# Will this change to a Trainium2 kernel pass its check?

The kernel runs 3 model parts in a row (gemma, jetmoe, whisper) on the 8 cores of one Trainium2 chip. It is written with Tile and Bass and kept as a source tree under src/, which a build step joins into one file. The check builds it, runs it in the instruction-level simulator with the race detector on, and compares the outputs with a reference. The source before the change passes.

## The change

~~~diff
--- a/src/common/order.py
+++ b/src/common/order.py
@@ -35,15 +35,12 @@
     def __init__(self, k, units, needs):
         self.k, self.units, self.needs = k, units, needs
         self.evacuate, self.pending = None, ""
-        self.loads = []
-    def run(self, names, load=True):
+    def run(self, names):
         for name in names.split():
             assert not self.pending or not self.needs(name, self.pending), (name, self.pending)
             after = self.units.pop(name)()
             self.settle()
             self.evacuate, self.pending = after, name
-            if self.loads and load:
-                self.k.stream.behind([self.loads.pop(0)], self.k.last)
     def settle(self):
         if self.evacuate:
             self.evacuate()
--- a/src/jetmoe/dispatch.py
+++ b/src/jetmoe/dispatch.py
@@ -28,10 +28,11 @@
     return SUMS.one(k.bank[k.map.banks("gathered") :], j)
 def gather_tile(k, b):
     for j in range(ND):
-        k.nc.tensor.matmul(
+        last = k.nc.tensor.matmul(
             gather_place(k, j), x_blocks(k, b)[:, j, :], k.pick[:, b, :],
             start=b == 0 and j % PER_BANK == 0, stop=b == TB - 1, skip_group_check=True,
         )
+    return last
 def slot_scales_prepare(k, b):
     parts = [part[:, b : b + 1] for part in k.rs_parts]
     split(k.nc, *parts, k.rstd[:, b : b + 1])
@@ -42,9 +43,10 @@
 def slot_scales(k, b):
     out = slot_scales_place(k)
     for n in range(2):
-        k.nc.tensor.matmul(
+        last = k.nc.tensor.matmul(
             out, k.rs_wide[b][:, n], k.pick[:, b, :], start=False, stop=(b, n) == (TB - 1, 1), skip_group_check=True
         )
+    return last
 def take_slot_scales(k):
     return copy(k.nc, DVE, k.slot_rstd[:], slot_scales_place(k))
 def evacuate_gathered(k, numbers):
--- a/src/jetmoe/order.py
+++ b/src/jetmoe/order.py
@@ -75,8 +75,9 @@
         slot_scales(k, earlier)
     last_bank(k)
     k.tc.mark_branch_hint_location(FALL_BACK, "LikelyTaken", [PE, DVE, POOL])
-    gather_tile(k, TB - 1)
+    last = gather_tile(k, TB - 1)
     keep_own_rows(k, TB - 1)
+    return last
 def last_scale(k):
     sum_squares(k, TB - 1)
     scale_tile(k, TB - 1)
--- a/src/jetmoe/routed.py
+++ b/src/jetmoe/routed.py
@@ -44,20 +44,23 @@
 def head(banks):
     return [(j, f) for b in range(banks) for j in range(HEAD) for f in range(PER_BANK * b, min(PER_BANK * (b + 1), NF))]
 def gate_projection(k, p):
-    cut, rows, wait = 6 * PER_BANK, HEAD + 1, k.nc.tensor.wait_ge
-    order = head(6) + [(HEAD, f) for f in range(cut)]
+    cut, rows, wait = 6 * PER_BANK, HEAD + 2, k.nc.tensor.wait_ge
+    order = head(6) + [(j, f) for j in range(HEAD, rows) for f in range(cut)]
     for fs in (range(cut, NF - 1), (NF - 1,)):
         order += [(j, f) for j in range(rows) for f in fs]
     order += [(j, f) for j in range(rows, ND) for f in range(NF)]
+    def last_tile():
+        for _ in shared_products(k, TB - 1):
+            pass
+        k.last_shared.then_inc(p.tile3, 1)
+    def scale_slots():
+        slot_scales(k, TB - 1).then_inc(p.slots, 1)
     def turn_all():
-        slot_scales(k, TB - 1)
         wait(p.tile3, 3)
         shared_turn(k).then_inc(p.tile3, 1)
-    for _ in shared_products(k, TB - 1):
-        pass
-    k.last_shared.then_inc(p.tile3, 1)
-    before = {(HEAD, 0): turn_all, (0, cut): lambda: wait(p.slots, 1), (0, NF - 1): lambda: wait(p.tile3, 5)}
-    Projection(k, p, 0).run(order, before)
+        wait(p.slots, 2)
+    before = {(HEAD, 0): last_tile, (HEAD + 1, 0): scale_slots, (0, cut): turn_all}
+    Projection(k, p, 0).run(order, before | {(0, NF - 1): lambda: wait(p.tile3, 5)})
 def gate_banks():
     for b in range(N_BANKS):
         yield b, slice(PER_BANK * b, min(PER_BANK * (b + 1), NF))
@@ -68,7 +71,7 @@
     for b, fs in gate_banks():
         n = fs.stop - fs.start
         src, sg, scale = SUMS.of_bank(k.bank[b], n), k.sg[:, fs, :], slot_scale(k, n)
-        waits = [(p.slots, 1), (p.filled, b + 1)]
+        waits = [(p.slots, 2), (p.filled, b + 1)]
         step(nc.vector, waits, lambda: nc.vector.tensor_tensor(sg, src, scale, mult), p.scaled)
         step(nc.scalar, [(p.scaled, b + 1)], lambda: nc.scalar.activation(sg, sg, AF.Silu), p.gated)
     for b, fs in gate_banks():
@@ -90,7 +93,7 @@
         gate_projection(k, p)
         shared_activate(k, TB - 1, p.tile3)
         step(nc.scalar, [(p.tile3, 4)], lambda: take_turned(k), p.tile3)
-        step(nc.vector, [(p.tile3, 4)], lambda: take_slot_scales(k), p.slots)
+        step(nc.vector, [(p.slots, 1)], lambda: take_slot_scales(k), p.slots)
         activate_gate(k, p)
 def up_section(k, p):
     freed = {(0, PER_BANK * b): lambda b=b: k.nc.tensor.wait_ge(p.scaled, b + 1) for b in range(N_BANKS)}
--- a/src/schedule.py
+++ b/src/schedule.py
@@ -16,10 +16,9 @@
 )
 from src.jetmoe.plan import place_gates, place_x as place_x_jetmoe
 from src.whisper.config import D as D_WHISPER
-from src.whisper.loads import load_first, load_qkv
+from src.whisper.loads import load_first, load_rest
 from src.whisper.order import (
-    before_x, cross_half, early_units, first_norm, first_residual, late_keys, mlp_half as whisper_mlp, queries,
-    self_attention,
+    before_x, cross_half, early_units, first_norm, first_residual, mlp_half as whisper_mlp, queries, self_attention,
 )
 from src.whisper.plan import open_exchange, place_first, place_late, place_middle, place_small, place_x
 def gemma(g, j):
@@ -61,12 +60,11 @@
     registers(j)
     sum_parts(g, 3)
     share_tile(j, 1, lambda: share(g, 3, "z"))
+    take_tile(j, 2)
     output_columns(g, 3)
-    take_tile(j, 2)
     scale_tile(j, 2)
     share_tile(j, 2, lambda: hand_on(3))
-    feed(j, 10, g.ex_out.last_send)
-    last_tile(j)
+    feed(j, 10, last_tile(j))
     for t in range(NT):
         store_gemma(g, t)
     end_gemma(g)
@@ -94,10 +92,9 @@
     for i in range(len(BATCHES)):
         finish_batch(j, i, hand_on)
         if i == 1:
-            load_qkv(w, j.ex.last_send)
+            load_rest(w, j.ex.last_send)
     early_units(w, "K01 K10 T20 T21 K11")
     end(j)
-    late_keys(w)
 def whisper(j, w):
     open_exchange(w)
     place_small(w)
--- a/src/whisper/layer_norm.py
+++ b/src/whisper/layer_norm.py
@@ -7,7 +7,7 @@
     nc, tile = k.nc, k.map.tile
     st = tile("keep", "ln1_st", [T, 3, 6], F32)
     for n, (lo, hi) in enumerate(CHUNKS):
-        arrived = nc.vector.bn_stats(out=st[:, n, :], in_=k.x[:, lo:hi])
+        nc.vector.bn_stats(out=st[:, n, :], in_=k.x[:, lo:hi])
     mv = tile("keep", "ln1_mv", [T, 2], F32)
     nc.vector.bn_aggr(out=mv[:], in_=st[:])
     rstd = tile("keep", "ln1_rstd", [T, 1], F32)
@@ -16,7 +16,6 @@
         nc.vector.tensor_scalar(
             out=k.xn[:, cols], in0=k.x[:, cols], scalar1=mv[:, 0:1], scalar2=rstd[:], op0=ALU.subtract, op1=ALU.mult
         )
-    return arrived
 def ln1_transpose(k):
     pt = k.map.bank("hT", [P, 6, T], BF16)
     pt2 = k.map.bank("hT", [P, 4, T], BF16, turn=1)
--- a/src/whisper/loads.py
+++ b/src/whisper/loads.py
@@ -1,5 +1,4 @@
-from src.common.stream import Load, as_row, by_partition, by_tile, whole
-from src.whisper.config import NK, NM
+from src.common.stream import Load, as_row, by_partition, by_tile, in_steps, whole
 def vectors(k):
     first = [(k.rowsA[n : n + 1], s) for n, s in enumerate(("g_a", "b_a"))]
     first += [(k.b_qkv[:, n], "b_" + s) for n, s in enumerate("qkv")] + [(k.b_ck[:], "b_ck")]
@@ -14,27 +13,20 @@
 def load_first(k):
     keys = [mem(k, 0), *halves(k.w_ck, by_partition(k.ins["w_ck"])), mem(k, 1), mem(k, 2)]
     k.stream.section("whisper_first", [vectors(k)[0], *keys])
-def load_qkv(k, after):
-    w_qkv = [whole(w, by_partition(k.ins["w_" + s])) for w, s in zip(k.w_qkv, "qkv")]
-    k.stream.section("whisper_qkv", [*w_qkv, mem(k, 3)], after=after)
-def load_second(k, after):
-    wo = k.ins["w_o"][:, :].rearrange("(i r) c -> r i c", r=320)
-    mid = k.ins["w_o"][:, :].rearrange("(i r) c -> i r c", r=320)[:, 128:192].rearrange("i (s q) c -> i s (q c)", q=2)
-    full = Load([k.w_oO], [(k.w_oO[:, 0::2], wo[0:128]), (k.w_oO[:, 1::2], wo[192:320])])
-    middle = Load([k.w_oC], [(k.w_oC[:].rearrange("p q c -> p (q c)"), mid)])
-    up_bias = Load([k.b_up], [(k.b_up[:], as_row(k.ins["b_up"]))])
-    k.stream.section("whisper_second", [vectors(k)[1], full, middle, up_bias], after=after, window=(3, 3))
-def middle_loads(k):
-    w_cq = whole(k.w_cq, by_partition(k.ins["w_cq"]))
-    groups = [mem(k, 4), w_cq, mem(k, 5)], halves(k.w_cv, by_partition(k.ins["w_cv"]))
-    return [[piece for load in group for piece in load.pieces] for group in groups]
-def late_loads(k):
+def load_rest(k, after):
     ins = k.ins
-    wco = ins["w_co"][:, :].rearrange("(i r) c -> r i c", r=320)
-    wup = by_partition(ins["w_up"])
-    wd = by_partition(ins["w_down"])
-    co = [(k.w_coO[:, 0::2], wco[0:128]), (k.w_coO[:, 1::2], wco[192:320]), (k.w_coC[:], wco[128:192])]
-    up = [(k.w_up[:, a : a + 1], wup[:, a : a + 1]) for a in range(NK)]
-    down = [(k.w_down[:, m, lo : lo + 640], wd[:, m, lo : lo + 640]) for m in range(NM) for lo in (0, 640)]
-    return co + up + down
+    def by_pair(name):
+        return ins[name][:, :].rearrange("(i r) c -> r i c", r=320)
+    def outer(tile, name):
+        rows = by_pair(name)
+        return Load([tile], [(tile[:, 0::2], rows[0:128]), (tile[:, 1::2], rows[192:320])])
+    w_qkv = [whole(w, by_partition(ins["w_" + s])) for w, s in zip(k.w_qkv, "qkv")]
+    middle = ins["w_o"][:, :].rearrange("(i r) c -> i r c", r=320)[:, 128:192].rearrange("i (s q) c -> i s (q c)", q=2)
+    w_o = [outer(k.w_oO, "w_o"), Load([k.w_oC], [(k.w_oC[:].rearrange("p q c -> p (q c)"), middle)])]
+    w_cv = halves(k.w_cv, by_partition(ins["w_cv"]))
+    w_co = [outer(k.w_coO, "w_co"), Load([k.w_coC], [(k.w_coC[:], by_pair("w_co")[128:192])])]
+    up_bias = Load([k.b_up], [(k.b_up[:], as_row(ins["b_up"]))])
+    mlp = [in_steps(k.w_up, by_partition(ins["w_up"]), 2), in_steps(k.w_down, by_partition(ins["w_down"]), 1)]
+    loads = [*w_qkv, mem(k, 3), vectors(k)[1], mem(k, 4), mem(k, 5), *w_o, whole(k.w_cq, by_partition(ins["w_cq"]))]
+    k.stream.section("whisper_rest", [*loads, *w_cv, *w_co, up_bias, *mlp], after=after)
 
--- a/src/whisper/order.py
+++ b/src/whisper/order.py
@@ -9,7 +9,6 @@
 )
 from src.whisper.cross_kv import kv_units, reads, swap_k, swap_v
 from src.whisper.layer_norm import ln1_normalize, ln1_transpose
-from src.whisper.loads import late_loads, load_second, middle_loads
 from src.whisper.mlp import (
     down, exchange_partials, final_residual, fold_up, gather_output, mlp, reduce_columns, store,
 )
@@ -23,18 +22,14 @@
     constants(k)
     core_registers(k)
     k.bg = Background(k, kv_units(k), reads)
-    k.late = late_loads(k)
-    k.middle = middle_loads(k)
     feature_columns(k, k.rowsA, k.lnA, k.map.bank("ln_rows", [P, NK, 2]))()
     qkv_bias(k)
 def early_units(k, names):
     k.bg.run(names)
     k.bg.settle()
-def late_keys(k):
-    k.stream.behind([piece for pieces in k.middle for piece in pieces], k.last)
 def first_norm(k):
     k.mem_banks, k.kv_banks = "memT", "kv"
-    load_second(k, ln1_normalize(k))
+    ln1_normalize(k)
     k.warm(3, 4)
     ln1_transpose(k)
     k.warm(4, 4)
@@ -47,7 +42,6 @@
     project_qkv(k, 2)
 def self_attention(k):
     run = k.bg.run
-    k.bg.loads += k.late
     self_transposes(k)
     run("K20 T30 T31")
     self_scores(k, 0)
@@ -89,15 +83,15 @@
     spread_cq(k)
     bg.run("V10 V11 V20")
     cross_q(k)
-    bg.run("V21", load=False)
+    bg.run("V21")
     swap_cq(k)
     cross_q_tiles(k)
     bg.settle()
     swap_v(k, 0, 3)
     k.kv_banks = "kv_last"
     k.res2 = residual(k, "residual2", k.x1f, 5, 2, "res2", more=6)
-def value(k, f, load=True):
-    k.bg.run("V%d0 V%d1" % (f, f), load=load)
+def value(k, f):
+    k.bg.run("V%d0 V%d1" % (f, f))
     k.bg.settle()
     swap_v(k, f, f + 1)
 def scores(k):
@@ -108,9 +102,9 @@
     cross_scores(k, 1)
     cross_softmax(k, 1)
     k.nc.scalar.preload_act_table_set("gelu_apprx_tanh_and_others")
-    value(k, 4, load=False)
+    value(k, 4)
     cross_norm(k, 0)
-    value(k, 5, load=False)
+    value(k, 5)
 def mix(k):
     for j, g in ((0, 0), (1, 0), (0, 1), (1, 1)):
         cross_transpose(k, j, g)
@@ -126,7 +120,6 @@
     fold_up(k, (0, 1, 2))
     co_projection(k, lambda: k.warm(2, 3))
     fold_up(k, (3, 4))
-    k.stream.behind(k.bg.loads, k.sums_sent)
     final_residual(k)
     k.warm(4, 6)
 def cross_half(k):
~~~

## Review

The change moves Whisper loads into one section, reorders the routed gate projection with a new slots count, and shifts take_tile and feed in the schedule. What does src/jetmoe/routed.py hold before the change: who waits on slots and tile3, and in which order?

~~~text
$ cat -n src/jetmoe/routed.py | sed -n '1,80p'
1	from src.common.ring import Blocks, Signals
2	from src.common.steps import critical, step
3	from src.common.types import AF, ALU, P
4	from src.jetmoe.config import (
5	    BLOCKS_PER_PIECE, CAP, HEAD, ND, NF, N_BANKS, N_GROUPS, N_PIECES, ONCE, PER_BANK, SUMS, TB,
6	)
7	from src.jetmoe.dispatch import slot_scales, take_slot_scales
8	from src.jetmoe.shared import shared_activate, shared_products, shared_turn, take_turned
9	class Pipeline:
10	    def __init__(self, k):
11	        for name in ("started", "descending", "tile3", "slots", "scaled", "gated", "weighed", "upped", "filled", "summed", "sent"):
12	            setattr(self, name, k.sems.one(name))
13	        for name in ("full", "cut", "turned", "rows"):
14	            setattr(self, name, k.sems.many(name, N_GROUPS))
15	        self.freed = k.ring.freed
16	        self.signal = Signals()
17	def slots_matmul(k, out, lhsT, rhs, first, **how):
18	    if first:
19	        return k.nc.tensor.matmul(out, lhsT, rhs, skip_group_check=True, **how)
20	    reg = k.shape_reg
21	    return k.nc.tensor.matmul(
22	        out.shape_from_register(reg), lhsT, rhs.shape_from_register(reg), skip_group_check=True, **how
23	    )
24	class Projection:
25	    def __init__(self, k, p, phase):
26	        self.k, self.p, self.phase = k, p, phase
27	        self.blocks = Blocks(k.ring, k.nc.tensor, phase * N_PIECES, N_PIECES, BLOCKS_PER_PIECE)
28	    def run(self, order, before=()):
29	        k, p, phase = self.k, self.p, self.phase
30	        before = dict(before)
31	        for j, f in order:
32	            w = self.blocks.at(j * NF + f, P)
33	            before.pop((j, f), lambda: None)()
34	            b, slot = divmod(f, PER_BANK)
35	            mm = slots_matmul(
36	                k, SUMS.one(k.bank, f), w, k.hT[:, j, :],
37	                first=j == 0, start=j == 0 and slot == 0, stop=j == ND - 1,
38	            )
39	            sems = [p.started] if (phase, j, f) == (1, 0, 0) else []
40	            if j == ND - 1 and (slot == PER_BANK - 1 or f == NF - 1):
41	                sems.append(p.filled)
42	            p.signal(mm, *sems, *self.blocks.used(j * NF + f))
43	        assert not before
44	def head(banks):
45	    return [(j, f) for b in range(banks) for j in range(HEAD) for f in range(PER_BANK * b, min(PER_BANK * (b + 1), NF))]
46	def gate_projection(k, p):
47	    cut, rows, wait = 6 * PER_BANK, HEAD + 1, k.nc.tensor.wait_ge
48	    order = head(6) + [(HEAD, f) for f in range(cut)]
49	    for fs in (range(cut, NF - 1), (NF - 1,)):
50	        order += [(j, f) for j in range(rows) for f in fs]
51	    order += [(j, f) for j in range(rows, ND) for f in range(NF)]
52	    def turn_all():
53	        slot_scales(k, TB - 1)
54	        wait(p.tile3, 3)
55	        shared_turn(k).then_inc(p.tile3, 1)
56	    for _ in shared_products(k, TB - 1):
57	        pass
58	    k.last_shared.then_inc(p.tile3, 1)
59	    before = {(HEAD, 0): turn_all, (0, cut): lambda: wait(p.slots, 1), (0, NF - 1): lambda: wait(p.tile3, 5)}
60	    Projection(k, p, 0).run(order, before)
61	def gate_banks():
62	    for b in range(N_BANKS):
63	        yield b, slice(PER_BANK * b, min(PER_BANK * (b + 1), NF))
64	def slot_scale(k, n):
65	    return k.slot_rstd[:].rearrange("p (f s) -> p f s", f=1).to_broadcast([P, n, CAP])
66	def activate_gate(k, p):
67	    nc, mult = k.nc, ALU.mult
68	    for b, fs in gate_banks():
69	        n = fs.stop - fs.start
70	        src, sg, scale = SUMS.of_bank(k.bank[b], n), k.sg[:, fs, :], slot_scale(k, n)
71	        waits = [(p.slots, 1), (p.filled, b + 1)]
72	        step(nc.vector, waits, lambda: nc.vector.tensor_tensor(sg, src, scale, mult), p.scaled)
73	        step(nc.scalar, [(p.scaled, b + 1)], lambda: nc.scalar.activation(sg, sg, AF.Silu), p.gated)
74	    for b, fs in gate_banks():
75	        sg, scale = k.sg[:, fs, :], slot_scale(k, fs.stop - fs.start)
76	        step(nc.vector, [(p.gated, b + 1)], lambda: nc.vector.tensor_tensor(sg, sg, scale, mult), p.weighed)
77	def multiply_up(k, p):
78	    for b, fs in gate_banks():
79	        src, dst, sg = SUMS.of_bank(k.bank[b], fs.stop - fs.start), k.hid[:, fs, :], k.sg[:, fs, :]
80	        waits = [(p.weighed, b + 1), (p.filled, N_BANKS + b + 1)]
~~~

The old order puts the shared products before the projection; slots is waited at 1 on PE and DVE, tile3 reaches 5 by steps. The new order holds HEAD + 2 rows open before the last banks. How does the rest of the file order sections?

~~~text
$ cat -n src/jetmoe/routed.py | sed -n '80,150p'
80	        waits = [(p.weighed, b + 1), (p.filled, N_BANKS + b + 1)]
81	        step(k.nc.vector, waits, lambda: k.nc.vector.tensor_tensor(dst, src, sg, ALU.mult), p.upped)
82	def gate_section(k, p):
83	    nc = k.nc
84	    slots = k.ring.holding(0, N_PIECES)
85	    used = [k.hsT, *k.hs, k.sg_shared, k.rstd, k.const.ident, k.sg, k.hT, k.slot_rstd, *k.bank]
86	    used += [k.rs_wide[-1], k.pick, k.ws, k.x_main, k.x_rest]
87	    with critical(k, "gate", {(p.tile3, 5): used + slots}):
88	        k.shape_reg = nc.tensor.shape_register(0)
89	        nc.tensor.move_shape([k.shape_reg], [[(1, k.n_slots)]])
90	        gate_projection(k, p)
91	        shared_activate(k, TB - 1, p.tile3)
92	        step(nc.scalar, [(p.tile3, 4)], lambda: take_turned(k), p.tile3)
93	        step(nc.vector, [(p.tile3, 4)], lambda: take_slot_scales(k), p.slots)
94	        activate_gate(k, p)
95	def up_section(k, p):
96	    freed = {(0, PER_BANK * b): lambda b=b: k.nc.tensor.wait_ge(p.scaled, b + 1) for b in range(N_BANKS)}
97	    slots, once = k.ring.holding(N_PIECES + ONCE, 2 * N_PIECES), k.ring.holding(N_PIECES, N_PIECES + ONCE)
98	    done = {(p.started, 1): [k.hid, *k.bank, *slots], (p.upped, N_BANKS): [k.sg, k.hT, *once]}
99	    with critical(k, "up", done):
100	        Projection(k, p, 1).run(head(N_BANKS) + [(j, f) for j in range(HEAD, ND) for f in range(NF)], freed)
101	        multiply_up(k, p)
~~~

routed.py imports Blocks and Signals from src/common/ring.py. How do Blocks.at and Blocks.used turn a block number into a wait and a freed count, and must used come in order?

~~~text
$ cat -n src/common/ring.py | sed -n '1,80p'
1	from dataclasses import dataclass
2	@dataclass
3	class Feed:
4	    ring: "Ring"
5	    first: int
6	    sources: list
7	    def listed(self):
8	        return self.ring.holding(self.first, self.first + len(self.sources))
9	    def load(self, sync):
10	        ring = self.ring
11	        for i, (src, shape) in enumerate(self.sources, self.first):
12	            slot, turn = ring.place(i)
13	            if turn:
14	                sync.wait_ge(ring.freed, ring.before(i) + 1)
15	            size = 1
16	            for extent in shape:
17	                size *= extent
18	            dst = ring.slots[slot][:, 0:size]
19	            if len(shape) == 2:
20	                dst = dst.rearrange("p (a d) -> p a d", a=shape[0])
21	            sync.dma_start(out=dst, in_=src).then_inc(ring.fed[slot], 16)
22	class Ring:
23	    def __init__(self, sems, count, once=0):
24	        self.count, self.first, self.slots = count, count + once, []
25	        self.fed = sems.many("fed", count + once)
26	        self.freed = sems.one("freed")
27	    def place(self, i):
28	        if i < self.first:
29	            return i, 0
30	        turn, slot = divmod(i - self.first, self.count)
31	        return slot, turn + 1
32	    def before(self, i):
33	        slot, turn = self.place(i)
34	        return slot if turn == 1 else i - self.count
35	    def holding(self, first, end):
36	        return [self.slots[n] for n in dict.fromkeys(self.place(i)[0] for i in range(first, end))]
37	    def feed(self, first, sources):
38	        return Feed(self, first, sources)
39	    def take(self, engine, i):
40	        slot, turn = self.place(i)
41	        engine.wait_ge(self.fed[slot], 16 * (turn + 1))
42	        return self.slots[slot]
43	class Signals:
44	    def __init__(self):
45	        self.owed = []
46	    def __call__(self, instruction, *sems):
47	        queue = [*self.owed, *sems]
48	        if queue:
49	            instruction.then_inc(queue[0], 1)
50	        self.owed = queue[1:]
51	class Blocks:
52	    def __init__(self, ring, engine, first, count, per_piece):
53	        self.ring, self.engine, self.first, self.per_piece = ring, engine, first, per_piece
54	        self.left, self.pieces = [per_piece] * count, []
55	    def at(self, n, width):
56	        i, at = divmod(n, self.per_piece)
57	        while len(self.pieces) <= i:
58	            self.pieces.append(self.ring.take(self.engine, self.first + len(self.pieces)))
59	        return self.pieces[i][:, at * width : (at + 1) * width]
60	    def used(self, n):
61	        i = n // self.per_piece
62	        self.left[i] -= 1
63	        return [] if self.left[i] else [self.ring.freed]
~~~

Feed.load turns a load into a wait on the count of freed pieces that Ring.before gives (ring.py 14), so pieces freed out of order or a ring that holds too few pieces decide the ring hazard. What values have HEAD, NF, ND, PER_BANK, BLOCKS_PER_PIECE, ONCE and the ring count in src?

~~~text
$ grep -rnE '^(from|import)|=|lambda' src/jetmoe/config.py
1:from src.common.matmul import Accumulators
2:from src.common.plan import BANKS
3:from src.common.types import EIGHT, N_CORES, P
4:T = 512
5:TB = T // P
6:D = 2048
7:ND = D // P
8:COLS = 288
9:MAIN = 256
10:N_MAIN = 2 * (D // COLS)
11:E = 8
12:F = 2816
13:NF = F // P
14:FS = 1408
15:FSL = FS // N_CORES
16:FSA, FSB = P, FSL - P
17:FSJ = FSL // 16
18:DSL = D // N_CORES
19:OWN = T // N_CORES
20:QOWN = OWN // TB
21:EPS = 1e-5
22:CAP = 168
23:WIN = 32
24:STRIDE = 170
25:PER_BANK = 3
26:SUMS = Accumulators(PER_BANK, CAP, STRIDE)
27:N_BANKS = 8
28:UNIT = 2048
29:PIECE = 2 * UNIT
30:N_PIECES = ND * F // PIECE
31:BLOCKS_PER_PIECE = PIECE // P
32:RING = 11
33:ONCE = 2
34:HEAD = 3
35:GROUPS = ((0, 6), (6, 6), (12, 2), (14, 2))
36:N_GROUPS = len(GROUPS)
37:DOWN_BANKS = ((0, 3), (3, 3), (6, 3), (9, 3), (12, 2), (14, 2))
38:CUT_BANKS, TURN_BANKS, SUM_BANKS = (BANKS["jetmoe"][name] for name in ("cut", "turned", "sums"))
39:BATCHES = ((0,), (1,), (2, 3))
40:IN_SBUF = (2, 4, 8)
(45 lines in all)
~~~

With NF 22, ND 16 and 32 blocks a piece, piece 0 ends in the changed order at block (0,21), piece 1 at (1,21), piece 2 at (3,21), piece 3 at (5,17), so freed stays ordered. The dispatch side decides which bank holds the slot scales. Which bank does slot_scales write, with start=False, and which does gather_tile write?

~~~text
$ cat -n src/jetmoe/dispatch.py | sed -n '1,75p'
1	import concourse.bass as bass
2	from src.common.handover import Turned
3	from src.common.matmul import copy, evacuate_scaled
4	from src.common.norms import rsqrt, square_sum
5	from src.common.spread import split
6	from src.common.types import ACT, ALU, DVE, P
7	from src.jetmoe.config import CAP, COLS, D, EPS, MAIN, ND, N_MAIN, PER_BANK, STRIDE, SUMS, TB
8	def input_columns(k, block, t, own):
9	    for tile in k.x_send[t % 2]:
10	        block.release(tile)
11	    sources = [lambda j: own[:, j:MAIN:2], lambda j: own[:, bass.ds(k.rest_at + j, (COLS - MAIN) // 2, 2)]]
12	    Turned(k, block, k.g_own, "outT", t).send(sources, k.x_send[t % 2], (k.x_main[:, t], k.x_rest[:, t]))
13	def turned_blocks(k, tokens):
14	    main = [k.x_main[:, tokens, n // 2, n % 2, :] for n in range(N_MAIN)]
15	    return main + [k.x_rest[:, tokens, j, :] for j in range(ND - N_MAIN)]
16	def sum_squares(k, b):
17	    junk = k.map.tile("junk", f"junk{len(k.junk)}", [P, D])
18	    k.junk.append(junk)
19	    square_sum(k.nc, k.x[b], k.ssq[:, b : b + 1], junk[:])
20	    k.map.free("junk")
21	def norm_scale(k, b):
22	    col = slice(b, b + 1)
23	    k.nc.vector.tensor_scalar(k.mean[:, col], k.ssq[:, col], 1.0 / D, EPS, ALU.mult, ALU.add)
24	    rsqrt(k, k.rstd[:, col], k.mean[:, col])
25	def x_blocks(k, b):
26	    return k.x[b].rearrange("p (q j) -> p j q", j=ND)
27	def gather_place(k, j):
28	    return SUMS.one(k.bank[k.map.banks("gathered") :], j)
29	def gather_tile(k, b):
30	    for j in range(ND):
31	        k.nc.tensor.matmul(
32	            gather_place(k, j), x_blocks(k, b)[:, j, :], k.pick[:, b, :],
33	            start=b == 0 and j % PER_BANK == 0, stop=b == TB - 1, skip_group_check=True,
34	        )
35	def slot_scales_prepare(k, b):
36	    parts = [part[:, b : b + 1] for part in k.rs_parts]
37	    split(k.nc, *parts, k.rstd[:, b : b + 1])
38	    for n, part in enumerate(parts):
39	        copy(k.nc, DVE, k.rs_wide[b][:, n], part.to_broadcast([P, P]))
40	def slot_scales_place(k):
41	    return k.bank[6][:, 2 * STRIDE : 2 * STRIDE + CAP]
42	def slot_scales(k, b):
43	    out = slot_scales_place(k)
44	    for n in range(2):
45	        k.nc.tensor.matmul(
46	            out, k.rs_wide[b][:, n], k.pick[:, b, :], start=False, stop=(b, n) == (TB - 1, 1), skip_group_check=True
47	        )
48	def take_slot_scales(k):
49	    return copy(k.nc, DVE, k.slot_rstd[:], slot_scales_place(k))
50	def evacuate_gathered(k, numbers):
51	    banks = k.bank[k.map.banks("gathered") :]
52	    for n in numbers:
53	        js = slice(PER_BANK * n, min(PER_BANK * (n + 1), ND))
54	        src = SUMS.of_bank(banks[n], js.stop - js.start)
55	        if n % 2 == 0:
56	            gains = k.gT[:, js].rearrange("p (j s) -> p j s", s=1).to_broadcast(src.shape)
57	            k.nc.vector.tensor_tensor(k.hT[:, js, :], src, gains, ALU.mult)
58	        else:
59	            moves = [(k.hT[:, j, :], gather_place(k, j), j) for j in range(js.start, js.stop)]
60	            evacuate_scaled(k.nc, ACT, moves, k.gT)
~~~

The shared products are now emitted after the head of the gate projection. Which banks do shared_products, shared_turn and shared_activate write and read, and what do they wait for?

~~~text
$ cat -n src/jetmoe/shared.py | sed -n '1,80p'
1	from src.common.matmul import accumulate, copy, turn
2	from src.common.steps import step
3	from src.common.types import ACT, AF, ALU, BF16, N_CORES, P, ts
4	from src.jetmoe.config import DSL, FSA, FSB, FSJ, FSL, OWN, TB
5	from src.jetmoe.dispatch import turned_blocks
6	def shared_bank(k, b):
7	    return k.bank[k.map.banks("shared")[b]]
8	def shared_products(k, b):
9	    out = shared_bank(k, b)[:, 0 : 2 * FSL].rearrange("p (n f) -> p n f", n=2)
10	    pairs = [(x, k.ws[:, :, n, :]) for n, x in enumerate(turned_blocks(k, b))]
11	    half = len(pairs) // 2
12	    accumulate(k.nc, out, pairs[:half], last=False)
13	    yield
14	    k.last_shared = accumulate(k.nc, out, pairs[half:], first=False)
15	def shared_activate(k, b, sem=None):
16	    nc, bank = k.nc, shared_bank(k, b)
17	    rs, sg, hs = k.rstd[:, b : b + 1], k.sg_shared, k.hs[b]
18	    def by_block(ap):
19	        return ap.rearrange("p (i j) -> p j i", j=FSJ)
20	    def activate():
21	        return nc.scalar.activation(sg[:], bank[:, 0:FSL], AF.Silu, scale=rs)
22	    def multiply():
23	        out, up = hs[:].rearrange("p (j i) -> p j i", j=FSJ), by_block(bank[:, FSL : 2 * FSL])
24	        return nc.vector.scalar_tensor_tensor(out, up, rs, by_block(sg[:]), ALU.mult, ALU.mult)
25	    step(nc.scalar, [(sem, 1)] if sem else [], activate, sem)
26	    step(nc.vector, [(sem, 2)] if sem else [], multiply, sem)
27	def turned_places(k):
28	    bank = k.bank[k.map.banks("shared_turned")][:].bitcast(BF16).rearrange("p (a b q) -> p a b q", a=2, b=TB)
29	    return bank[:, 0], bank[0:FSB, 1]
30	def shared_turn(k):
31	    for place, f in zip(turned_places(k), (slice(0, FSA), slice(FSA, FSL))):
32	        last = turn(k.nc, k.const.ident, [(place[:, b, :], hs[:, f]) for b, hs in enumerate(k.hs)])
33	    return last
34	def take_turned(k):
35	    for a, (place, rows) in enumerate(zip(turned_places(k), (FSA, FSB))):
36	        last = copy(k.nc, ACT, k.hsT[0:rows, a, :].rearrange("p (b q) -> p b q", b=TB), place)
37	    return last
38	def shared_gather(k):
39	    nj = P // 16
40	    return [
41	        k.ex_hidden.everyone(
42	            k.hs_all[:, js, :], src, tracked=True, repeat="R (j i) f -> S (R i) j f", sizes={"j": js.stop - js.start}
43	        )
44	        for src, js in ((k.hsT[:, 0, :], slice(0, nj)), (k.hsT[0:FSB, 1, :], slice(nj, FSJ)))
45	    ]
46	def shared_down_banks(k):
47	    return [k.bank[n] for n in k.map.banks("shared_rows")]
48	def shared_down_products(k, p):
49	    for b in range(TB):
50	        place = shared_down_banks(k)[b // 2][:, ts(b % 2, DSL)]
51	        for j in range(FSJ):
52	            mm = k.nc.tensor.matmul(
53	                place, k.hs_all[:, j, ts(b, P)], k.wsd[:, j, :], start=j == 0, stop=j == FSJ - 1, skip_group_check=True
54	            )
55	            p.signal(mm, *[p.summed] * (j == FSJ - 1))
56	def take_shared_rows(k, p):
57	    for n, bank in enumerate(shared_down_banks(k)):
58	        rows = k.s_send[:, ts(n, 2), :].rearrange("p b f -> p (b f)")
59	        step(k.nc.scalar, [(p.summed, 2 * n + 2)], lambda: k.nc.scalar.copy(rows, bank[:, 0 : 2 * DSL]), p.sent)
60	def shared_rows_exchange(k):
61	    sx = k.sx[0:OWN, :].rearrange("m (r f) -> m r f", r=N_CORES)
62	    k.ex.everyone(sx, k.s_send[:], tracked=True, rearrange="R (S i) b f -> S (i b) R f").wait()
~~~

The order of take_tile, output_columns and share_tile in the schedule is changed. What is the order in src/schedule.py?

~~~text
$ cat -n src/schedule.py | sed -n '24,103p'
24	from src.whisper.plan import open_exchange, place_first, place_late, place_middle, place_small, place_x
25	def gemma(g, j):
26	    attention_half(g)
27	    place_gates(j)
28	    load_gates(j)
29	    first_units(g)
30	    begin_loads(j)
31	    feed(j, 4)
32	    other_units(g, 1)
33	    g.map.free("w1")
34	    feed(j, 5)
35	    other_units(g, 2)
36	def gemma_to_jetmoe(g, j):
37	    place_x_jetmoe(j)
38	    place_output(g, j.x_main, j.x_rest)
39	    j.x = in_place(g.out_all, D_JETMOE)
40	    def hand_on(t):
41	        input_columns(j, g.ex_out, t, g.x1[:, t, :])
42	    first_part(j)
43	    feed(j, 8)
44	    down_tile(g, 0, hand_on)
45	    down_tile(g, 1, hand_on)
46	    second_part(j)
47	    down_tile(g, 2, hand_on)
48	    third_part(j)
49	    down_tile(g, 3, hand_on, lambda: fourth_part(j))
50	    g.map.free("wd", "hid")
51	    g.ex_out.release(g.part[0])
52	    g.map.free("part0")
53	    begin_start(j)
54	    take_tile(j, 0)
55	    scale_tile(j, 0)
56	    share_tile(j, 0)
57	    output_columns(g, 2)
58	    take_tile(j, 1)
59	    hand_on(2)
60	    scale_tile(j, 1)
61	    registers(j)
62	    sum_parts(g, 3)
63	    share_tile(j, 1, lambda: share(g, 3, "z"))
64	    output_columns(g, 3)
65	    take_tile(j, 2)
66	    scale_tile(j, 2)
67	    share_tile(j, 2, lambda: hand_on(3))
68	    feed(j, 10, g.ex_out.last_send)
69	    last_tile(j)
70	    for t in range(NT):
71	        store_gemma(g, t)
72	    end_gemma(g)
73	def jetmoe(g, j, w):
74	    g.map.free("rows")
75	    fall_back(j)
76	    j.map.free("keep", "temp")
77	    feed(j, len(j.pieces))
78	    place_x(w)
79	    projections(j, w.x_landing)
80	def jetmoe_to_whisper(j, w):
81	    def hand_on(k, i):
82	        cols = batch_columns(i)
83	        n = min(cols.stop, D_WHISPER) - cols.start
84	        if n > 0:
85	            to_everyone(k.ex, w.x_landing, slice(cols.start, cols.start + n), k.near[i][0:OWN:TB, 0, 0:n])
86	    start_rows(j)
87	    place_first(w)
88	    load_first(w)
89	    rows(j)
90	    place_middle(w)
91	    w.warm = Warm(w, j.warm.zeros)
92	    before_x(w)
93	    early_units(w, "T00 T01 k_bias T10 T11 K00")
94	    for i in range(len(BATCHES)):
95	        finish_batch(j, i, hand_on)
96	        if i == 1:
97	            load_qkv(w, j.ex.last_send)
98	    early_units(w, "K01 K10 T20 T21 K11")
99	    end(j)
100	    late_keys(w)
101	def whisper(j, w):
102	    open_exchange(w)
103	    place_small(w)
~~~

load_rest puts the Whisper loads that load_first leaves into one section behind one instruction, and behind is no longer used. How do section, window, after, behind and in_steps work in src/common/stream.py?

~~~text
$ cat -n src/common/stream.py | sed -n '1,80p'
1	from dataclasses import dataclass
2	from src.common.order import start_after
3	from src.common.steps import critical
4	from src.common.types import P
5	N_SEMS = 24
6	@dataclass
7	class Load:
8	    tiles: list
9	    pieces: list
10	def by_partition(ap):
11	    rest = " ".join("abc"[: len(ap.shape) - 1])
12	    return ap.rearrange(f"(p k) {rest} -> p k {rest}", p=P)
13	def by_tile(ap):
14	    rest = " ".join("abc"[: len(ap.shape) - 1])
15	    return ap.rearrange(f"(t p) {rest} -> p t {rest}", p=P)
16	def as_row(ap):
17	    return ap.rearrange("(o n) -> o n", o=1)
18	def in_steps(tile, src, step):
19	    return Load([tile], [(tile[:, i : i + step], src[:, i : i + step]) for i in range(0, tile.shape[1], step)])
20	def whole(tile, src):
21	    return Load([tile], [(tile[:], src)])
22	class Stream:
23	    def __init__(self, tc, sems):
24	        self.tc, self.nc, self.sems = tc, tc.nc, sems
25	        self.turns = sems.many("load", N_SEMS)
26	        self.began = sems.one("stream_began")
27	        self.turn = 0
28	    def _listed(self, load, counts, done):
29	        for dst, src in load.pieces:
30	            sem = self.turns[self.turn % N_SEMS]
31	            self.turn += 1
32	            counts[sem] = counts.get(sem, 0) + 16
33	            done.setdefault((sem, counts[sem]), []).extend(load.tiles)
34	            yield sem, counts[sem], dst, src
35	    def section(self, name, loads, after=None, window=None):
36	        counts, done, queue = {}, {}, []
37	        for load in loads:
38	            if isinstance(load, Load):
39	                queue.extend(self._listed(load, counts, done))
40	            else:
41	                done.setdefault((self.began, 1), []).extend(load.listed())
42	                queue.append(load)
43	        sync, landed = self.nc.sync, []
44	        with critical(self, name, done) as section:
45	            if after is not None:
46	                start_after(self.tc, section, after)
47	            if (self.began, 1) in done:
48	                sync.nop().then_inc(self.began, 1)
49	            for item in queue:
50	                if not isinstance(item, tuple):
51	                    item.load(sync)
52	                    continue
53	                sem, value, dst, src = item
54	                if window and len(landed) >= max(window):
55	                    sync.wait_ge(*landed[-window[1]])
56	                if len(landed) >= N_SEMS:
57	                    sync.wait_ge(*landed[-N_SEMS])
58	                sync.dma_start(out=dst, in_=src).then_inc(sem, 16)
59	                landed.append((sem, value))
60	    def behind(self, pieces, earlier):
61	        for n, (dst, src) in enumerate(pieces):
62	            load = self.nc.sync.dma_start(out=dst, in_=src)
63	            if n == 0:
64	                start_after(self.tc, load.ins, earlier)
65	    def aside(self, engine, pieces):
66	        for dst, src in pieces:
67	            engine.dma_start(out=dst, in_=src)
~~~

The tiles that the single section fills must exist when load_rest is called, right after finish_batch 1. Where does src/whisper/plan.py place w_up, w_down, w_coO, w_cv, mem and b_up, and in which place function?

~~~text
$ cat -n src/whisper/plan.py | sed -n '1,80p'
1	from src.common.arena import Space
2	from src.common.types import F32, N_CORES, P
3	from src.whisper.config import CW, D, HF, NF, NK, NM, T, TC, UP
4	def place_x(k):
5	    k.x_landing = k.map.tile("x", "x", [P, D])
6	    k.x = k.x_landing[0:T, :]
7	def place_first(k):
8	    m: Space = k.map
9	    k.w_qkv = [m.tile("load1", "w_" + n, [P, NK, CW]) for n in "qkv"]
10	    k.w_ck = [m.tile("load1", f"w_ck{n}", [P, 5, 320]) for n in range(2)]
11	    k.b_qkv = m.tile("load1", "b_qkv", [1, 3, CW])
12	    k.b_ck = m.tile("load1", "b_ck", [1, 320])
13	    k.rowsO = m.tile("load1", "rowsO", [3, CW])
14	    k.b_cq = m.tile("load1", "b_cq", [1, CW])
15	    k.mem = [m.tile("load2", f"mem{f}", [P, D]) for f in range(4)]
16	    k.b_cv = m.tile("load3", "b_cv", [1, 320])
17	    k.w_oO = m.tile("load3", "w_oO", [P, N_CORES, CW])
18	    k.w_oC = m.tile("load3", "w_oC", [P, 2, CW])
19	    k.rowsA = m.tile("load4", "rowsA", [2, D])
20	    k.rowsB = m.tile("load3", "rowsB", [4, D])
21	    k.b_qkvb = m.tile("keep", "b_qkvb", [T, 3, CW])
22	    k.lnA = m.tile("keep", "lnA", [P, NK, 2], F32)
23	    k.lnB = m.tile("keep", "lnB", [P, NK, 4])
24	    k.mask = m.tile("keep", "mask", [T, T])
25	    k.second = m.tile("keep", "second", [1, 2])
26	    k.eps = m.tile("keep", "eps", [P, 1], F32)
27	    k.QA, k.QB, k.QC = (m.tile("keep", n, [P, 120]) for n in ("QA", "QB", "QC"))
28	    k.every16 = m.tile("keep", "every16", [P, 16])
29	    k.b_ckf = m.tile("keep", "b_ckf", [P, 3], F32)
30	    k.b_cvb = m.tile("keep", "b_cvb", [P, 320])
31	    k.own = m.tile("keep", "own", [80, 2, 7], F32)
32	    k.xb = m.tile("keep", "xb", [80, 2, T], F32)
33	    k.upGB = m.tile("keep", "upGB", [P, NM, 2], F32)
34	    k.xn = m.tile("temp", "xn", [T, D])
35	    k.qk = m.tile("temp", "qk", [T, 2, CW])
36	    k.v = m.tile("temp", "v", [T, CW])
37	def place_middle(k):
38	    m = k.map
39	    k.mem += [m.tile("mem", f"mem{f}", [P, D]) for f in (4, 5)]
40	    k.w_cq = m.tile("w_mid", "w_cq", [P, NK, CW])
41	    k.w_cv = [m.tile("w_mid", f"w_cv{n}", [P, 5, 320]) for n in range(2)]
42	    k.w_coO = m.tile("w_mid", "w_coO", [P, N_CORES, CW])
43	    k.w_up = m.tile("w_up", "w_up", [P, NK, UP])
44	    k.w_coC = m.tile("w_up", "w_coC", [64, 4, CW])
45	    k.b_up = m.tile("w_up", "b_up", [1, UP])
46	    k.w_down = m.tile("w_down", "w_down", [P, NM, D])
47	    k.P = [m.tile(region, f"P{j}", [120, 2 * HF]) for j, region in enumerate(("w_up", "w_down"))]
48	    k.memT = m.tile("memT", "memT", [P, NK, HF])
49	    k.kn = m.tile("kv", "kn", [P, 2 * HF])
50	    k.vn = m.tile("kv", "vn", [P, NF, 320])
51	    k.kco = m.tile("kv", "kco", [P, HF])
52	def place_small(k):
53	    m = k.map
54	    k.hT = m.tile("small", "hT", [P, NK, T])
55	    k.sP = m.tile("small", "sP", [T, 3, T])
56	    k.qkT = m.tile("small", "qkT", [P, 2, T])
57	    k.qkcT = m.tile("small", "qkcT", [64, 2, T])
58	    k.sPT = [m.tile("small", f"sPT{n}", [T, 2 - n, T]) for n in range(2)]
59	    k.mixO = m.tile("small", "mixO", [P, T])
60	    k.mixC = m.tile("small", "mixC", [32, T])
61	    k.s_mx, k.s_nm, k.s_sum, k.s_rl = (m.tile("small", "s_" + n, [T, 3], F32) for n in ("mx", "nm", "sum", "rl"))
62	    k.sel = m.tile("small", "sel", [120, 2, P])
63	    k.tok = m.tile("small", "tok", [120, 2, T])
64	    k.tokC = m.tile("small", "tokC", [120, TC])
65	def place_late(k):
66	    m = k.map
67	    k.PT = m.tile("late1", "PT", [P, 12, 240])
68	    k.cq_rows = m.tile("late1", "cq_rows", [2, 2, CW])
69	    k.row_of = m.tile("late1", "row_of", [2, 2, T])
70	    k.cq_gb = m.tile("late1", "cq_gb", [T, 2, CW], F32)
71	    k.cq = m.tile("late1", "cq", [T, CW])
72	    k.c_mx, k.c_nm, k.c_rl = (m.tile("late1", n, [120, 2], F32) for n in ("c_mx", "c_nm", "c_rl"))
73	    k.c_sum = m.tile("late1", "c_sum", [120, 3], F32)
74	    k.c_R = m.tile("late1", "c_R", [120, 2, T])
75	    k.c_RC = m.tile("late1", "c_RC", [120, TC])
76	    k.norm = m.tile("late1", "norm", [P, T + TC], F32)
77	    k.cmixO = m.tile("late1", "cmixO", [P, T])
78	    k.cmixC = m.tile("late1", "cmixC", [64, TC])
79	    k.res3 = m.tile("late1", "res3", [T, CW], F32)
80	    k.spread3 = m.tile("late2", "spread3", [P, 2, T], F32)
~~~

Bank numbers are still open. Where do w_down, kv, late1, late2 and the jetmoe banks shared, shared_turned and gathered lie in src/common/plan.py?

~~~text
$ cat -n src/common/plan.py | sed -n '80,150p'
80	    "w_up": _at(_JETMOE, "slot1", 0, 18432),
81	    "land2": _at(_JETMOE, "slot1", 18432, 6144),
82	    "w_down": _at(_JETMOE, "slot4", 0, 15872),
83	    "land": _at(_JETMOE, "slot4", 15872, 8704),
84	    "memT": _at(_JETMOE, "slot8", 0, 15360),
85	    "kv": _at(_JETMOE, "slot8", 15360, 8448),
86	    "kv_in": _at(_JETMOE, "slot7", 0, 6912),
87	    "residual": _JETMOE["early"],
88	    "late1": _at(_JETMOE, "rows", 0, 12288),
89	    "residual2": _at(_JETMOE, "rows", 12288, 3968),
90	    "late2": _JETMOE["arrive"],
91	}
92	PLAN = {"all": _ALL, "gemma": _GEMMA, "jetmoe": _JETMOE, "whisper": _WHISPER}
93	BANKS = {
94	    "gemma": {
95	        "xT": (0, 1, 6),
96	        "k": 2,
97	        "v": 3,
98	        "q": (4, 5),
99	        "rot": 7,
100	        "scores": 6,
101	        "pT": 1,
102	        "mix": 7,
103	        "g_a2": 7,
104	        "g_m2": 2,
105	        "y": (2, 3),
106	        "row_y": 1,
107	        "row_x": 1,
108	        "row_z": (0, 0, 0, 7),
109	        "sum_y": 0,
110	        "sum_x": 6,
111	        "sum_z": (0, 0, 7, 7),
112	        "x1T": 0,
113	        "r2": 6,
114	        "w_gate": (4, 2),
115	        "w_up": (5, 3),
116	        "w_gate_section": (0, 2, 4),
117	        "w_up_section": (1, 3, 5),
118	        "y2": (6, 7, 4),
119	        "y2_sum": (2, 3, 2, 7),
120	    },
121	    "jetmoe": {
122	        "route": 5,
123	        "weigh": 1,
124	        "outT": (1, 1, 7, 7),
125	        "all": tuple(range(N_BANKS)),
126	        "shared": (0, 0, 0, 7),
127	        "shared_turned": 7,
128	        "shared_rows": (6, 7),
129	        "gathered": 1,
130	        "cut": ({"vector": 0, "scalar": 1}, {"vector": 2, "scalar": 3}, {"vector": 4}, {"scalar": 5}),
131	        "turned": ((6, 7), (6, 7), (0, 1), (4, 5)),
132	        "sums": ({"vector": 2, "scalar": 3}, {"vector": 6, "scalar": 7}, {"vector": 0}, {"scalar": 1}),
133	    },
134	    "whisper": {
135	        "ln_rows": 5,
136	        "b_qkv": 4,
137	        "hT": (7, 5),
138	        "x_own": 3,
139	        "qk": 6,
140	        "v": 7,
141	        "qkT": 5,
142	        "qkcT": 7,
143	        "self_scores": (6, 5, 7),
144	        "self_pT": 6,
145	        "self_mix": 5,
146	        "memT_early": (4, 5),
147	        "kv_early": (4, 5),
148	        "memT": (0, 1),
149	        "kv": (2, 3, 4),
150	        "kv_last": (6, 7),
~~~

Tile 3's shared products and turn use bank 7, gathered starts at bank 1 and the scales sit in bank 6, so f 21 waits on tile3 5 and f 18 on slots 2. For the Whisper section, what are NM, NK, UP and the other sizes that set the number of pieces?

~~~text
$ grep -rnE '^(NM|NK|UP|NF|CW|D|HF|FF|MLP|F) *=|alloc_semaphore|self\.(nc|tc)\.|N_SEMS|stream\.section|Stream\(|in_steps\(' src
src/jetmoe/config.py:6:D = 2048
src/jetmoe/config.py:12:F = 2816
src/jetmoe/config.py:13:NF = F // P
src/jetmoe/loads.py:8:    k.stream.section("jetmoe_gates", loads)
src/jetmoe/loads.py:22:    k.stream.section("jetmoe_shared", loads)
src/jetmoe/loads.py:38:    k.stream.section(f"ring{first}", [k.ring.feed(first, k.pieces[first:end])], after=after)
src/whisper/config.py:3:D = 1280
src/whisper/config.py:4:NK = 10
src/whisper/config.py:5:CW = 160
src/whisper/config.py:6:HF = 768
src/whisper/config.py:7:NF = 6
src/whisper/config.py:8:UP = 640
src/whisper/config.py:9:NM = 5
src/whisper/loads.py:16:    k.stream.section("whisper_first", [vectors(k)[0], *keys])
src/whisper/loads.py:19:    k.stream.section("whisper_qkv", [*w_qkv, mem(k, 3)], after=after)
src/whisper/loads.py:26:    k.stream.section("whisper_second", [vectors(k)[1], full, middle, up_bias], after=after, window=(3, 3))
src/gemma/config.py:4:D = 2304
src/gemma/config.py:8:FF = 9216
src/gemma/config.py:10:NF = FC // P
src/gemma/loads.py:17:        return in_steps(tile, by_partition(ins[name]), 6)
src/gemma/loads.py:26:    wo = in_steps(k.wo, by_tile(ins["w_o"]), 2)
src/gemma/loads.py:29:    k.stream.section("gemma_first", loads)
src/gemma/loads.py:38:    k.stream.section(f"gemma_{name}", [main_rows(k, name, 0, 2)], after=after)
src/gemma/loads.py:43:    k.stream.section(f"gemma_gate_up{g}", [main_rows(k, name, g, 8) for name in ("w_gate", "w_up")], after=after)
src/gemma/loads.py:46:    k.stream.section("gemma_down", [whole(w, rows[:, i]) for i, w in enumerate(k.w_down)])
src/gemma/qkv.py:32:    yield from accumulate_in_steps(k.nc, ps[:], [(k.wk[:, kk, :], k.xT[u][:, kk, :]) for kk in range(KD)], (8,))
src/gemma/qkv.py:50:        yield from accumulate_in_steps(k.nc, ps[:, h, :], pairs, (8, 17) if h == 0 else (8,))
src/gemma/oproj.py:15:    yield from accumulate_in_steps(nc, y[:], pairs, (7,))
src/common/stream.py:5:N_SEMS = 24
src/common/stream.py:18:def in_steps(tile, src, step):
src/common/stream.py:25:        self.turns = sems.many("load", N_SEMS)
src/common/stream.py:30:            sem = self.turns[self.turn % N_SEMS]
src/common/stream.py:43:        sync, landed = self.nc.sync, []
src/common/stream.py:56:                if len(landed) >= N_SEMS:
src/common/stream.py:57:                    sync.wait_ge(*landed[-N_SEMS])
src/common/stream.py:62:            load = self.nc.sync.dma_start(out=dst, in_=src)
src/common/constants.py:9:        self.nc.vector.memset(self.ones32[:], 1.0)
src/common/constants.py:11:        self.nc.vector.memset(self.ones[:], 1.0)
src/common/constants.py:14:        self.nc.gpsimd.memset(self.ident[:], 0.0)
src/common/constants.py:17:        self.nc.gpsimd.memset(self.minus_half[:], -0.5)
(46 lines in all)
~~~

NM is 5 and NK is 10, so whisper_rest holds 21 + 5 + 5 = 31 pieces. The whisper_rest section has its own waits on SP. Which instructions in src use the sync engine?

~~~text
$ grep -rnE 'nc\.sync|\.sync\.|look_back|\.aside\(|SYNC|\bSP\b' src
src/jetmoe/route.py:4:from src.common.types import ACT, ALU, AX, BF16, DVE, F32, I32, P, PE, POOL, SP
src/jetmoe/route.py:72:    engines = [PE, DVE, ACT, POOL, SP]
src/jetmoe/loads.py:4:from src.common.types import ACT, N_CORES, P, SP, ts
src/jetmoe/loads.py:36:    k.stream.aside(k.nc.scalar, gains + gates)
src/jetmoe/loads.py:40:    for _, rank in k.net.topology.arms(SP):
src/jetmoe/loads.py:41:        k.nc.sync.dma_start(out=k.sx[OWN + b : P : TB, :], in_=k.x[b][ts(rank, QOWN), :])
src/jetmoe/combine.py:4:from src.common.types import ACT, ALU, BF16, DVE, F32, P, SP, ts
src/jetmoe/combine.py:70:    store_on_root(k, {SP: near + far})
src/whisper/mlp.py:7:from src.common.types import ACT, AF, ALU, DVE, F32, P, SP
src/whisper/mlp.py:98:    store_on_root(k, {ACT: [(k.out[:, 640:], flat[:, 640:])], SP: [(k.out[:, 0:640], flat[:, 0:640])]})
src/whisper/order.py:1:from src.common.order import Background, look_back
src/whisper/order.py:144:    look_back(k.nc, [k.x_landing, *k.w_qkv, *k.w_ck, *k.mem[:4], k.w_oO, k.w_oC, k.rowsB, k.rowsO, k.b_up])
src/gemma/down.py:5:from src.common.types import ACT, ALU, DVE, N_CORES, P, SP, ts
src/gemma/down.py:32:    store_on_root(k, {SP: [(rows, k.out_all[t][:].rearrange("p r c -> p (r c)"))]})
src/gemma/loads.py:7:    k.stream.aside(k.nc.scalar, [(k.xs[:], by_tile(k.ins["x"])[:, :, mine])])
src/common/handover.py:3:from src.common.types import ACT, BF16, DVE, P, POOL, SP
src/common/handover.py:23:    queues = {SP: k.nc.sync, ACT: k.nc.scalar, POOL: k.nc.gpsimd}
src/common/handover.py:24:    engines = {**by_engine, SP: None}
src/common/stream.py:43:        sync, landed = self.nc.sync, []
src/common/stream.py:62:            load = self.nc.sync.dma_start(out=dst, in_=src)
src/common/order.py:19:def look_back(nc, tiles):
src/common/order.py:20:    hold(nc.sync, tiles)
src/common/types.py:7:PE, DVE, ACT, POOL, SP = (
src/common/types.py:12:    mybir.EngineType.SP,
~~~

SP carries loads and stores, look_back's hold and the waits of the load sections, and route.py 72 lists it among its engines. The look_back list at line 144 of src/whisper/order.py names some load tiles and gives no reason to need the others, which likely are ordered by their readers. It stays open, with the Gemma exchange order. Does the changed kernel pass the build, the race detector and the comparison?

## Verdict

1. The change moves tile 3's shared products to before block (3,0) of the gate projection and its slot scales from there to before block (4,0), raises slots to 2, moves ring feed 10 and one take_tile, and loads what load_first leaves of Whisper in one section.
2. Ring: the changed order of gate_projection with NF 22 and 32 blocks a piece finishes pieces 0, 1, 2, 3 at blocks (0,21), (1,21), (3,21), (5,17), so freed (ring.py 14) keeps its order. Pieces 0 to 12 need no freed wait.
3. Banks: plan.py 126-129 puts tile 3's shared sums and the turn in bank 7; dispatch.py 41 puts scales in bank 6. Head banks are 0 to 5. Block f 18 follows slots 2, block f 21 follows tile3 5.
4. Counts: PE raises slots first, DVE waits for 1 and raises it to 2. DVE's earlier wait needs tile3 2, which ACT raises once PE has raised tile3 to 1; PE does that before it raises slots. No cycle follows.
5. tile3 5 still follows the products, scales and turn on PE, so the done list stays true for x_main, ws and pick.
6. Whisper: 31 pieces exceed 24 semaphores; stream.py 56-57 orders reuse inside the section. place_middle (schedule.py 90) precedes the call.
7. The heaviest risk is SP order: the store of combine.py 70 stands behind the section, whose waits need its own loads and batch 1's send. Gemma's exchange internals and the look_back list were not closed; both are likely safe.

Forecast: passes.

## The check

~~~text
tile_stack_gemma_jetmoe_whisper.py: 50 modules, 3262 lines
Relative error of output 0 in the simulator: 7.934e-03
Relative error of output 1 in the simulator: 8.977e-03
Relative error of output 2 in the simulator: 1.011e-02
1 passed
~~~

## What the pass rests on

The check passed with relative errors 7.934e-03, 8.977e-03 and 1.011e-02, so the changed source holds. The new wait on slots 2 in turn_all separates DVE's read of the scales from PE's next sums in bank 6. Does the detector report that pair when only this wait is taken away?

The wait for slots 2 on PE in turn_all (src/jetmoe/routed.py) guards bank 6 at offset 2*STRIDE. DVE copies the slot scales from there in take_slot_scales and then raises slots to 2; PE afterwards writes block (0,20), the third place of the same bank, with f 20 = 3*6 + 2. Without the wait, PE has only tile3 3 and its own order, which do not show that DVE's copy is finished, so the copy and the matmul are unordered.

~~~diff
--- a/src/jetmoe/routed.py
+++ b/src/jetmoe/routed.py
@@ -58,7 +58,6 @@
     def turn_all():
         wait(p.tile3, 3)
         shared_turn(k).then_inc(p.tile3, 1)
-        wait(p.slots, 2)
     before = {(HEAD, 0): last_tile, (HEAD + 1, 0): scale_slots, (0, cut): turn_all}
     Projection(k, p, 0).run(order, before | {(0, NF - 1): lambda: wait(p.tile3, 5)})
 def gate_banks():
~~~

The build likely succeeds and the race detector likely ends the run with a RaceCondition in bank 6, between DVE's read of the slot scales and a PE matmul of the gate projection.

~~~text
tile_stack_gemma_jetmoe_whisper.py: 50 modules, 3261 lines
E   concourse.bass_interp.WorkerRaceCondition: Worker process crashed during simulation: 1 (exit code 1), 2 (exit code 1), 3 (exit code 1), 4 (exit code 1), 5 (exit code 1), 6 (exit code 1), 7 (exit code 1)
E   Worker 1 raised bass_rust.PsumBankConflict: PSUM bank conflict (core 0): PE WRITE(jetmoe_all_130_3824) and the earlier DVE READ(jetmoe_all_130_3824) both use PSUM bank 6, partitions 0-31, and nothing orders them: the earlier instruction is DVE instruction #304 and engine PE is only synchronized with DVE instructions through #303. Two engines may not access one 2048-byte PSUM bank within the same 32-partition quadrant at the same time, reads included and whether or not their bytes overlap (here partitions 0-127 on DVE and 0-127 on PE): the bank is one single-ported RAM per partition and the hardware does not arbitrate. On trn2 the NEFF runs to completion and NRT reports TRAINIUM_NC_ERROR_TYPE_PSUM_COLLISION (NRT_EXEC_COMPLETED_WITH_ERR, code 1004), a colliding read can return corrupted data and a colliding Activation or DVE write is mostly dropped; measured for every pairing of a PE write, an Activation read or write and a DVE read or write in one block, clean across quadrants and across banks. Order the two with a semaphore wait, or put them on different banks. (neuron-cc's sched
E   Prior Instruction I-7190 : DVE TensorCopy wait:S[Activation_88]>=117 out=[dt.float32@jetmoe_slot_rstd_3806_set:[[168, 128], [1, 168]]] in=[dt.float32@jetmoe_all_130_3824_set+340:[[512, 128], [1, 168]]]  update:S[slots]++1 layer=timed_kernel
E   Current Instruction I-6912 :  PE Matmult out=[dt.float32@jetmoe_all_130_3824_set:[[512, 128], [1, 168]]] in=[dt.bfloat16@jetmoe_hT_3803_set:[[2688, 128], [1, 168]], dt.bfloat16@jetmoe_slot0_2341_set+2304:[[4096, 128], [1, 128]]] start_tensor_calc=True stop_tensor_calc=False tile_size=(128, 128) tile_position=(0, 0)  layer=timed_kernel
E   Prior READ AP: PhysicalAccessPattern(ap=[[512, 128], [1, 168]], offset=340, dtype=dt.float32, dynamic_ap_info=None, memref='jetmoe_all_130_3824', memsetref='jetmoe_all_130_3824_set', shape_register=None, bass_ap=None)
E   Current WRITE AP: PhysicalAccessPattern(ap=[[512, 128], [1, 168]], offset=0, dtype=dt.float32, dynamic_ap_info=None, memref='jetmoe_all_130_3824', memsetref='jetmoe_all_130_3824_set', shape_register=None, bass_ap=None)
E   Prior Instruction Traceback:
E     File "test_sim_stack_gemma_jetmoe_whisper.py", line 1161, in test_tile_stack_gemma_jetmoe_whisper
E       _rtest()
E     File "test_sim_stack_gemma_jetmoe_whisper.py", line 867, in test_tile_stack_gemma_jetmoe_whisper
E       _ret = tile_stack_gemma_jetmoe_whisper_kernel(tc, ins, outs)
E     File "src/main.py:17, in tile_stack_gemma_jetmoe_whisper_kernel
E       schedule__run_program(*layers)
E     File "src/schedule.py:114, in schedule__run_program
E       schedule__jetmoe(g, j, w)
E     File "src/schedule.py:77, in schedule__jetmoe
E       jetmoe_order__projections(j, w.x_landing)
E     File "src/jetmoe/order.py:95, in jetmoe_order__projections
E       jetmoe_routed__gate_section(k, k.p)
E     File "src/jetmoe/routed.py:95, in jetmoe_routed__gate_section
E       common_steps__step(nc.vector, [(p.slots, 1)], lambda: jetmoe_dispatch__take_slot_scales(k), p.slots)
E     File "src/common/steps.py:7, in common_steps__step
E       done = issue()
E     File "src/jetmoe/routed.py:95, in <lambda>
E       common_steps__step(nc.vector, [(p.slots, 1)], lambda: jetmoe_dispatch__take_slot_scales(k), p.slots)
E     File "src/jetmoe/dispatch.py:51, in jetmoe_dispatch__take_slot_scales
E       return common_matmul__copy(k.nc, common_types__DVE, k.slot_rstd[:], jetmoe_dispatch__slot_scales_place(k))
E     File "src/common/matmul.py:14, in common_matmul__copy
E       return nc.vector.tensor_copy(out, in_) if engine == common_types__DVE else nc.scalar.copy(out=out, in_=in_)
E   Current Instruction Traceback:
E     File "test_sim_stack_gemma_jetmoe_whisper.py", line 1161, in test_tile_stack_gemma_jetmoe_whisper
E       _rtest()
E     File "test_sim_stack_gemma_jetmoe_whisper.py", line 867, in test_tile_stack_gemma_jetmoe_whisper
E       _ret = tile_stack_gemma_jetmoe_whisper_kernel(tc, ins, outs)
E     File "src/main.py:17, in tile_stack_gemma_jetmoe_whisper_kernel
E       schedule__run_program(*layers)
E     File "src/schedule.py:114, in schedule__run_program
E       schedule__jetmoe(g, j, w)
E     File "src/schedule.py:77, in schedule__jetmoe
E       jetmoe_order__projections(j, w.x_landing)
...
E       mm = jetmoe_routed__slots_matmul(
E     File "src/jetmoe/routed.py:19, in jetmoe_routed__slots_matmul
E       return k.nc.tensor.matmul(out, lhsT, rhs, skip_group_check=True, **how)
E   (The other workers' errors are in this exception's `raised`, and on stderr.)
1 failed
~~~

## Why

In src/jetmoe/routed.py, turn_all makes PE wait for slots 2 before block (0,18), the first gate block in bank 6. DVE raises slots to 2 after take_slot_scales has copied the scales out of that bank. The full change passed. With only that wait removed, worker 1 raised PsumBankConflict: the read was DVE instruction #304, and PE was synchronized with DVE only through #303. The runs do not isolate the ring order, the tile3 waits or section whisper_rest.

The try slipped in tying the hazard to the copied bytes, hence to block (0,20). The reported write starts at offset 0, the read at 340: they shared only the bank.

PE's gate sums in bank 6 held when they waited for the slots value that DVE raises after copying the scales, and failed without that wait.

Read before the verdict: src/jetmoe/routed.py:1-80, src/jetmoe/routed.py:80-150, src/common/ring.py:1-80, src/jetmoe/dispatch.py:1-75, src/jetmoe/shared.py:1-80, src/schedule.py:24-103, src/common/stream.py:1-80, src/whisper/plan.py:1-80, src/common/plan.py:80-150.
